# Will this change to a Trainium2 kernel pass its check?

The kernel runs 3 model parts in a row (tinystar, lstm, stablelm) on the 8 cores of one Trainium2 chip. It is written with Tile and Bass and kept as a source tree under src/, which a build step joins into one file. The check builds it, runs it in the instruction-level simulator with the race detector on, and compares the outputs with a reference. The source before the change passes.

## The change

~~~diff
--- a/src/common/norm.py
+++ b/src/common/norm.py
@@ -1,4 +1,3 @@
-from contextlib import nullcontext
 from src.common import moves
 from src.common.types import Act, Alu
 def stats(s, chunks, p, eps):
@@ -12,9 +11,8 @@
     s.dve.wait_self()
     s.dve.mark(nc.vector.tensor_scalar(p.rstd[:], p.mv[:, 1:2], eps, None, Alu.add))
     s.hand(s.dve, p.rstd, p.st, p.mv)
-def power(lanes, c, p, send=None):
-    with lanes.tc.issue_after(send.ins) if send is not None else nullcontext():
-        lanes.nc.gpsimd.tensor_tensor(p.rstd[:], p.rstd[:], c.minus_half[:], Alu.pow)
+def power(lanes, c, p):
+    lanes.nc.gpsimd.tensor_tensor(p.rstd[:], p.rstd[:], c.minus_half[:], Alu.pow)
 def centre(s, out, x, p):
     return s.dve.mark(s.lanes.nc.vector.tensor_scalar(out, x, p.mv[:, 0:1], p.rstd[:, 0:1], Alu.subtract, Alu.mult))
 def turn(s, c, bank, ps, tiles, ready):
--- a/src/duet.py
+++ b/src/duet.py
@@ -52,17 +52,26 @@
         return lambda s: self.decode.spread(s, g)
     def mixed(self, g):
         return lambda s: self.decode.mix(s, g)
+    def taken(self, half):
+        def piece(s):
+            self.decode.take(s, 2 * half)
+            self.decode.take(s, 2 * half + 1)
+            self.decode.new_weights(s, half)
+        return piece
+    def finished(self, half):
+        return lambda s: self.decode.finish(s, half)
     def pieces(self):
         low, high = (0, 1), (2, 3)
         return (
             (self.second_drive, self.pump(3), self.drive(1, low), self.turn(4)),
             (self.drive(1, high), self.own_inputs, self.columns, self.pump(3), self.drive(2, low), self.turn(2), self.decode.prepare),
             (self.product(0), self.drive(2, (2,)), self.first_rows, self.pump(2), self.drive(2, (3,)), self.turned_rows(0), self.turn(4)),
-            (self.statistics, self.pump(3), self.drive(3, low + high), self.turn(2)),
+            (self.pump(3), self.drive(3, low + high), self.turn(2)),
             (self.own_columns, self.pump(3), self.qkv(0), self.qkv(1), self.rotate),
-            (self.pump(3), self.queries, self.product(1), self.scores(0), self.scores(1), self.turned_rows(1), self.rows(0)),
-            (self.pump(3), self.rows(1), self.scores(2), self.scores(3), self.weigh(0), self.weigh(1), self.rows(2, 3), self.spread(0), self.spread(1)),
-            (self.pump(4), self.qkv(2), self.mixed(0), self.weigh(2), self.weigh(3), self.mixed(1), self.spread(2), self.spread(3), self.product(2)),
+            (self.pump(3), self.queries, self.product(1), self.scores(0), self.turned_rows(1), self.rows(0)),
+            (self.pump(3), self.product(2), self.scores(1), self.scores(2), self.rows(1), self.weigh(0), self.weigh(1), self.rows(2), self.spread(0), self.spread(1)),
+            (self.pump(4), self.scores(3), self.rows(3), self.weigh(2), self.weigh(3), self.qkv(2), self.mixed(0), self.mixed(1), self.spread(2),
+             self.taken(0), self.spread(3), self.finished(0), self.mixed(2), self.mixed(3)),
         )
     def sends(self):
         ls, sl, gather = self.ls, self.sl, self.exchange.gather
@@ -79,44 +88,30 @@
             load.small(s, self.ins, sl, self.vectors)
             self.keys.turn(s, 6)
         for n, (pieces, sends) in enumerate(zip(self.pieces(), self.sends())):
-            steps.run(lanes, arena, c, ls, n, self.exchange, pieces, sends)
             if n == 3:
-                norm.power(lanes, c, sl, self.exchange.cc.last_trigger)
+                steps.run(lanes, arena, c, ls, n, self.exchange, pieces, sends, (self.statistics,), lambda: norm.power(lanes, c, sl))
                 with Section(lanes, "centre") as s:
                     heads.turned(s, arena, c, sl)
-        self.mix()
+            else:
+                steps.run(lanes, arena, c, ls, n, self.exchange, pieces, sends)
+        with Section(lanes, "mix") as s:
+            self.taken(1)(s)
+            self.finished(1)(s)
+            self.turned_rows(2)(s)
         for half in range(2):
             self.exchange.gather(sl.mixall[half][:].rearrange("p r u b -> p r (u b)"), sl.mixt[half][:].rearrange("p u b -> p (u b)"))
+        output.run(lanes, arena, sl, 0)
+        with Section(lanes, "rows") as s:
+            self.product(3)(s)
+            self.turned_rows(3)(s)
+            s.sp.wait(s.act, s.act.n)
         self.exchange.to_first(*(outputs.rows(ls, i) for i in range(2, 4)))
+        output.run(lanes, arena, sl, 1)
         outputs.store_tokens()
         for i in range(1, 4):
             outputs.store_rows(i)
-        with Section(lanes, "warm") as s:
-            warm(s, arena, 0, self.c.ident[:], sl.w[2][:, 0:2, :], 5)
-            s.done(s.pe, sl.w[2], self.c.ident)
-        last = []
-        for half in range(2):
-            output.run(lanes, arena, sl, half)
-            rows = slice(half * 64, half * 64 + 64)
-            last.append((sl.y2all[half][rows], sl.y2[half][rows], lambda r, half=half, rows=rows: sl.y2all[half][rows, r, :]))
-        self.exchange.to_first(*last)
+        self.exchange.to_first(*((sl.y2all[half][rows], sl.y2[half][rows], lambda r, half=half, rows=rows: sl.y2all[half][rows, r, :])
+                                 for half, rows in enumerate((slice(0, 64), slice(64, 128)))))
         for half in range(2):
             outputs.store_last(sl.y2all[half], half)
-    def mix(self):
-        d = self.decode
-        with Section(self.lanes, "mix") as s:
-            d.take(s, 0)
-            d.take(s, 1)
-            d.new_weights(s, 0)
-            d.mix(s, 2)
-            d.finish(s, 0)
-            d.mix(s, 3)
-            self.turned_rows(2)(s)
-            d.take(s, 2)
-            d.take(s, 3)
-            d.new_weights(s, 1)
-            d.finish(s, 1)
-            self.product(3)(s)
-            self.turned_rows(3)(s)
-            s.sp.wait(s.dve, s.dve.n)
 
--- a/src/lstm/steps.py
+++ b/src/lstm/steps.py
@@ -1,7 +1,7 @@
 from src.common.order import Section
 from src.common.warm import warm
 from src.lstm import cell
-def run(lanes, arena, c, p, n, exchange, pieces, after):
+def run(lanes, arena, c, p, n, exchange, pieces, after, ahead=(), power=None):
     i, t = divmod(n, 2)
     with Section(lanes, f"step{n}") as s:
         s.early(s.pe, arena.pairs[i % 2])
@@ -19,10 +19,14 @@
             state = p.state[(n - 1) // 2]
             most, ready = cell.back(s, arena, p, i, t, state[:, (n - 1) % 2])
             s.hand(s.pe, state)
+        for piece in ahead:
+            piece(s)
         cell.advance(s, arena, p, i, t, most, ready)
         s.sp.wait(s.dve, s.dve.n)
         for piece in pieces:
             piece(s)
+    if power:
+        power()
     exchange.gather(p.state[i][:, t], p.send[t][:])
     for piece in after:
         piece()
~~~

## Review

The diff reorders pieces in src/duet.py and moves statistics ahead of cell.advance, so the owner of each piece matters. This read opens src/duet.py around its hunks: which piece calls which method of decode, and what do sends, first_rows, turned_rows, product and statistics do?

~~~text
$ cat -n src/duet.py | sed -n '1,80p'
1	from src.common import norm
2	from src.common.order import Section
3	from src.common.types import Act
4	from src.common.warm import warm
5	from src.lstm import cell, project, start, steps
6	from src.stablelm import attend, heads, load, output
7	class Duet:
8	    def __init__(self, lanes, arena, c, ls, sl, keys, stream, exchange, ins, vectors):
9	        self.lanes, self.arena, self.c, self.ls, self.sl, self.stream, self.exchange = lanes, arena, c, ls, sl, stream, exchange
10	        self.keys, self.decode = keys, attend.Decode(lanes.nc, arena, c, sl)
11	        self.own, self.vectors, self.ins = lanes.dma(), vectors, ins
12	    def turn(self, n):
13	        return lambda s: self.keys.turn(s, n)
14	    def pump(self, n):
15	        return lambda s: self.stream.pump(s, n)
16	    def drive(self, i, quarters, step=(0, 1)):
17	        return lambda s: cell.drive(s, self.arena, self.c, self.ls, i, quarters, step)
18	    def second_drive(self, s):
19	        self.drive(0, range(4), (1,))(s)
20	    def columns(self, s):
21	        load.columns(s, self.arena, self.c, self.sl, 4)
22	    def warm(self, n):
23	        def piece(s):
24	            warm(s, self.arena, 5, self.c.ident[:], self.ls.w_back[:, 0, :], n)
25	            s.done(s.pe, self.c.ident)
26	        return piece
27	    def own_inputs(self, s):
28	        project.own_columns(s, self.c, self.ls, s.dve)
29	    def product(self, i):
30	        return lambda s: project.product(s, self.arena, self.c, self.ls, i, 7)
31	    def turned_rows(self, i):
32	        return lambda s: project.turned(s, self.arena, self.c, self.ls, i, 7)
33	    def first_rows(self, s):
34	        project.first_rows(s, self.arena, self.c, self.ls, 6)
35	    def statistics(self, s):
36	        heads.statistics(s, self.sl)
37	    def own_columns(self, s):
38	        load.own_input(s, self.c, self.sl, self.own)
39	    def qkv(self, part):
40	        return lambda s: heads.project(s, self.arena, self.c, self.sl, part)
41	    def rotate(self, s):
42	        heads.rotate(s, self.sl)
43	    def queries(self, s):
44	        heads.spread(s, self.arena, self.c, self.sl, self.decode)
45	    def scores(self, g):
46	        return lambda s: self.decode.scores(s, g)
47	    def rows(self, *groups):
48	        return lambda s: self.decode.rows(s, *groups)
49	    def weigh(self, g):
50	        return lambda s: self.decode.weigh(s, g)
51	    def spread(self, g):
52	        return lambda s: self.decode.spread(s, g)
53	    def mixed(self, g):
54	        return lambda s: self.decode.mix(s, g)
55	    def pieces(self):
56	        low, high = (0, 1), (2, 3)
57	        return (
58	            (self.second_drive, self.pump(3), self.drive(1, low), self.turn(4)),
59	            (self.drive(1, high), self.own_inputs, self.columns, self.pump(3), self.drive(2, low), self.turn(2), self.decode.prepare),
60	            (self.product(0), self.drive(2, (2,)), self.first_rows, self.pump(2), self.drive(2, (3,)), self.turned_rows(0), self.turn(4)),
61	            (self.statistics, self.pump(3), self.drive(3, low + high), self.turn(2)),
62	            (self.own_columns, self.pump(3), self.qkv(0), self.qkv(1), self.rotate),
63	            (self.pump(3), self.queries, self.product(1), self.scores(0), self.scores(1), self.turned_rows(1), self.rows(0)),
64	            (self.pump(3), self.rows(1), self.scores(2), self.scores(3), self.weigh(0), self.weigh(1), self.rows(2, 3), self.spread(0), self.spread(1)),
65	            (self.pump(4), self.qkv(2), self.mixed(0), self.weigh(2), self.weigh(3), self.mixed(1), self.spread(2), self.spread(3), self.product(2)),
66	        )
67	    def sends(self):
68	        ls, sl, gather = self.ls, self.sl, self.exchange.gather
69	        rows = lambda i: lambda: self.exchange.to_first(self.outputs.rows(ls, i))
70	        tokens, store = lambda: self.outputs.tokens(self.exchange, ls), self.outputs
71	        return ((), (), (lambda: gather(sl.x[:], ls.first[:]),), (), (rows(0),), (), (rows(1), lambda: store.store_rows(0)), (tokens,))
72	    def run(self, outputs):
73	        self.outputs = outputs
74	        lanes, arena, c, ls, sl = self.lanes, self.arena, self.c, self.ls, self.sl
75	        start.send_inputs(ls, self.exchange)
76	        with Section(lanes, "start_state") as s:
77	            start.start_state(s, arena, c, ls)
78	            c.table(s, Act.Exp)
79	            load.small(s, self.ins, sl, self.vectors)
80	            self.keys.turn(s, 6)
~~~

Lines 30, 32 and 45 to 54 of src/duet.py map pieces to project.product, project.turned and the Decode class of src/stablelm/attend.py. Decode's take, new_weights, finish and mix are reordered by the diff. This read asks which banks and tiles each Decode method touches and what each one waits for.

~~~text
$ cat -n src/stablelm/attend.py | sed -n '1,80p'
1	from src.common import moves
2	from src.common.types import P, Act, Alu, Axis
3	from src.stablelm.config import CHUNK, E, HEADS, OWN, PARTS, PER, SCALE
4	from src.stablelm.heads import regroup
5	SCORES = MIX = (4, 5, 0, 1)
6	class Decode:
7	    def __init__(self, nc, arena, c, p):
8	        self.nc, self.arena, self.c, self.p = nc, arena, c, p
9	        self.counts = {}
10	    def note(self, s, lane, *key):
11	        self.counts.setdefault((s, *key), []).append((lane, lane.n))
12	    def follow(self, s, lane, *key):
13	        for other, n in self.counts.get((s, *key), ()):
14	            lane.wait(other, n)
15	    def prepare(self, s):
16	        for t in (self.p.qx, *self.p.px):
17	            s.dve.mark(self.nc.vector.memset(t[:], 0.0))
18	        s.done(s.dve, self.p.qx, *self.p.px)
19	    def scores(self, s, g):
20	        nc, p, bank = self.nc, self.p, SCORES[g]
21	        s.claim(s.pe, bank)
22	        ps = self.arena.bank(bank)[:, 0:P].rearrange("p (h b) -> p h b", b=PER)
23	        for keys in p.keys[PARTS * g:PARTS * (g + 1)]:
24	            s.claim(s.pe, ("turned", keys.name))
25	        self.follow(s, s.pe, "queries")
26	        for b in range(g * PER, (g + 1) * PER):
27	            keys = p.keys[b // CHUNK]
28	            for t in range(2):
29	                last = nc.tensor.matmul(ps[:, :, b % PER], lhsT=keys[:, b % CHUNK, :, t], rhs=p.qx[:, t, :, b], start=b % PER + t == 0,
30	                                        stop=b % PER + t == PER, skip_group_check=True)
31	        s.pe.mark(last)
32	        self.note(s, s.pe, "scored", g)
33	        for keys in p.keys[PARTS * g:PARTS * (g + 1)]:
34	            s.give(keys.name, s.pe)
35	        s.done(s.pe, p.qx, self.arena.pairs[bank // 2], *p.keys[PARTS * g:PARTS * (g + 1)])
36	    def turned_scores(self, g):
37	        return self.arena.bank(SCORES[g])[:, P:2 * P]
38	    def rows(self, s, *groups):
39	        p, counts = self.p, []
40	        for g in groups:
41	            self.follow(s, s.act, "scored", g)
42	            counts.append(moves.copy(s, s.act, p.scores[:, g, :], self.arena.bank(SCORES[g])[:, 0:P]))
43	            s.done(s.act, p.scores, self.arena.pairs[SCORES[g] // 2])
44	        for g, n in zip(groups, counts):
45	            s.pe.wait(s.act, n)
46	            s.pe.mark(self.nc.tensor.transpose(self.turned_scores(g), p.scores[:, g, :], self.c.ident32[:]))
47	            self.note(s, s.pe, "rows", g)
48	            s.done(s.pe, p.scores, self.arena.pairs[SCORES[g] // 2], self.c.ident32)
49	    def weigh(self, s, g):
50	        nc, p, pair = self.nc, self.p, self.arena.pairs[SCORES[g] // 2]
51	        col = lambda i: p.stat[:, i, g:g + 1]
52	        self.follow(s, s.dve, "rows", g)
53	        s.dve.mark(nc.vector.reduce_max(col(1), self.turned_scores(g), axis=Axis.X))
54	        s.dve.wait_self()
55	        n = s.dve.mark(nc.vector.tensor_scalar(col(1), col(1), col(0), -SCALE, Alu.max, Alu.mult))
56	        s.act.wait(s.dve, n)
57	        s.act.mark(nc.scalar.activation(p.weights[:, g, :], self.turned_scores(g), Act.Exp, bias=col(1), scale=SCALE, accum_out=col(3)))
58	        s.act.mark(nc.scalar.activation(col(2), col(0), Act.Exp, bias=col(1), scale=SCALE))
59	        s.give(SCORES[g], s.act)
60	        self.note(s, s.act, "weighed", g)
61	        s.done(s.dve, p.stat, pair)
62	        s.done(s.act, p.stat, p.weights, pair)
63	    def spread(self, s, g):
64	        nc, p = self.nc, self.p
65	        col = lambda i: p.stat[:, i, g:g + 1]
66	        self.follow(s, s.dve, "weighed", g)
67	        s.dve.mark(nc.vector.tensor_tensor(col(4), col(3), col(2), Alu.add))
68	        s.dve.wait_self()
69	        s.dve.mark(nc.vector.reciprocal(col(4), col(4)))
70	        s.dve.wait_self()
71	        s.dve.mark(nc.vector.tensor_scalar(p.weights[:, g, :], p.weights[:, g, :], col(4), None, Alu.mult))
72	        s.dve.mark(nc.vector.tensor_tensor(col(5), col(2), col(4), Alu.mult))
73	        s.dve.wait_self()
74	        s.dve.mark(nc.vector.transpose(p.back[:, g, :], p.weights[:, g, :]))
75	        s.dve.wait_self()
76	        src = p.back[:, g, :].rearrange("p (r s b) -> p r s b", r=2, s=2)
77	        out = p.px[g][:].rearrange("p r (h s) b -> p h r s b", s=2)
78	        s.act.wait(s.dve, s.dve.n)
79	        for h in range(HEADS):
80	            rows = slice(h * PER, (h + 1) * PER)
~~~

Lines 46 to 54 of src/duet.py send scores, rows, weigh, spread and mixed to Decode in src/stablelm/attend.py, whose later lines hold the rest of the class. This read asks how take, new_weights, mix and finish use PSUM banks, counters and waits in those lines.

~~~text
$ cat -n src/stablelm/attend.py | sed -n '81,160p'
81	            moves.copy(s, s.dve if h < 2 else s.act, out[rows, h], src[rows])
82	        for lane in (s.act, s.dve):
83	            self.note(s, lane, "spread", g)
84	            s.done(lane, p.stat, p.weights, p.back, p.px[g])
85	    def mix(self, s, g):
86	        nc, p, bank = self.nc, self.p, MIX[g]
87	        s.claim(s.pe, bank)
88	        self.follow(s, s.pe, "spread", g)
89	        ps = self.arena.bank(bank)[:, 0:8 * PER]
90	        for b in range(g * PER, (g + 1) * PER):
91	            values, at = p.values[b // CHUNK], b % PER * 8
92	            s.arrived(s.pe, values)
93	            for pair in range(2):
94	                last = nc.tensor.matmul(ps[:, at:at + 8], lhsT=values[:, b % CHUNK, pair * P:(pair + 1) * P], rhs=p.px[g][:, pair, :, b % PER],
95	                                        start=at == 0 and pair == 0, stop=b % PER == PER - 1 and pair == 1, skip_group_check=True)
96	        s.pe.mark(last)
97	        self.note(s, s.pe, "mixed", g)
98	        s.done(s.pe, p.px[g], self.arena.pairs[bank // 2], *p.values[PARTS * g:PARTS * (g + 1)])
99	    def take(self, s, g):
100	        p, pair = self.p, self.arena.pairs[MIX[g] // 2]
101	        src = self.arena.bank(MIX[g])[:, 0:8 * PER].rearrange("p (b h s) -> p s h b", h=HEADS, s=2)
102	        for t, lane in enumerate((s.act, s.dve)):
103	            rows = slice(t * E, (t + 1) * E)
104	            self.follow(s, lane, "mixed", g)
105	            moves.copy(s, lane, p.m1[rows, :, g * PER:(g + 1) * PER], src[rows, t])
106	            self.note(s, lane, "taken", g)
107	            s.give(MIX[g], lane)
108	            s.done(lane, p.m1, pair)
109	    def new_weights(self, s, half):
110	        rows = slice(half * 64, half * 64 + 64)
111	        for g in (2 * half, 2 * half + 1):
112	            self.follow(s, s.dve, "spread", g)
113	        s.dve.wait_self()
114	        s.claim(s.pe, 6)
115	        s.give(6, s.dve, regroup(s, self.p, self.arena.bank(6), self.p.stat[:, 5, :], self.p.stat[:, 6, :], half, rows))
116	    def finish(self, s, half):
117	        nc, p = self.nc, self.p
118	        rows = slice(half * 64, half * 64 + 64)
119	        for g in (2 * half, 2 * half + 1):
120	            self.follow(s, s.pe, "taken", g)
121	        s.claim(s.pe, 2 + half)
122	        ps = self.arena.bank(2 + half)[rows, 0:OWN]
123	        for h in range(HEADS):
124	            last = nc.tensor.matmul(ps[:, h * E:(h + 1) * E], lhsT=p.m1[:, h, rows], rhs=p.stack[:], start=h == 0, stop=h == 3, skip_group_check=True)
125	        n = s.pe.mark(last)
126	        heads = lambda t: t.rearrange("p (h e) -> p h e", e=E)
127	        new = heads(p.qkv[rows, 2 * OWN:])
128	        s.claim(s.dve, "qkv")
129	        s.dve.wait_self()
130	        s.dve.mark(nc.vector.tensor_tensor(heads(p.mix32[rows, :]), new, p.stat[rows, 6, :].unsqueeze(2).to_broadcast([64, HEADS, E]), Alu.mult))
131	        s.dve.wait_self()
132	        s.dve.wait(s.pe, n)
133	        n = s.dve.mark(nc.vector.tensor_tensor(p.mixb[rows, :], p.mix32[rows, :], ps, Alu.add))
134	        s.claim(s.pe, 7)
135	        s.pe.wait(s.dve, n)
136	        out = self.arena.bank16(7)[:, 0:P]
137	        n = moves.turn(s, self.c, out, [p.mixb[rows, u * P:(u + 1) * P] for u in range(2)], rows)
138	        s.give(7, s.dve, moves.copy_after(s, s.dve, p.mixt[half][:].rearrange("p u b -> p (u b)"), out, (s.pe, n)))
139	        s.done(s.pe, p.m1, p.stack, p.mixb, self.c.ident, self.arena.pairs[1], self.arena.pairs[3])
140	        s.alone(self.c, s.dve, p.mixt[half])
141	        s.done(s.dve, p.mix32, p.mixb, p.stat, p.qkv, self.arena.pairs[1], self.arena.pairs[3])
~~~

Lines 30 and 32 of src/duet.py pass product and turned_rows to src/lstm/project.py, and the diff moves product(2), product(3) and turned_rows(2). This read asks which PSUM bank and SBUF tiles product and turned share, and which waits keep them apart.

~~~text
$ cat -n src/lstm/project.py | sed -n '1,60p'
1	import concourse.bass as bass
2	from src.common import moves
3	from src.common.types import P, Act
4	from src.lstm.config import AHEAD, FT, KT, PER, SEQS
5	def own_columns(s, c, p, lane):
6	    for i, n in enumerate(AHEAD):
7	        src = p.xt[i][:].rearrange("p r (n f b) -> p n f r b", f=FT, b=PER)[:, :, bass.ds(c.pid % FT, 1)]
8	        out = p.xown[:, i:i + n, :].rearrange("p n (f r b) -> p n f r b", f=1, r=8)
9	        lane.mark((s.lanes.nc.scalar.copy if lane is s.act else s.lanes.nc.vector.tensor_copy)(out, src))
10	    s.done(lane, p.xown, *p.xt)
11	def product(s, arena, c, p, i, bank):
12	    nc = s.lanes.nc
13	    ps = arena.bank(bank)[:, 0:2 * SEQS]
14	    s.claim(s.pe, bank)
15	    for k in range(KT):
16	        nc.tensor.matmul(ps, lhsT=p.w_own[:, k, :], rhs=p.state[i][:, :, k, :], start=k == 0, stop=False)
17	    last = nc.tensor.matmul(ps, lhsT=c.ident[:], rhs=p.xown[:, 2 * i:2 * i + 2, :], start=False, stop=True)
18	    s.act.wait(s.pe, s.pe.mark(last))
19	    s.claim(s.act, "yt read")
20	    for t in range(2):
21	        out, src = p.yt[:, t, :].rearrange("p (b r) -> p r b", r=8), ps[:, t * SEQS:(t + 1) * SEQS].rearrange("p (r b) -> p r b", r=8)
22	        last = nc.scalar.activation(out, src, Act.Identity, bias=p.b_own[:, 0:1])
23	    n = s.act.mark(last)
24	    s.give(bank, s.act)
25	    s.give("yt", s.act, n)
26	    s.done(s.pe, p.w_own, p.state[i], p.xown, c.ident, arena.pairs[bank // 2])
27	    s.done(s.act, p.yt, p.b_own, arena.pairs[bank // 2])
28	def turned(s, arena, c, p, i, bank):
29	    ps = arena.bank16(bank)[0:SEQS, 0:2 * P]
30	    s.claim(s.pe, bank, "yt")
31	    n = moves.turn(s, c, ps, [p.yt[:, t, :] for t in range(2)])
32	    s.give("yt read", s.pe, n)
33	    s.give(bank, s.act, moves.copy_after(s, s.act, p.y1[i][:].rearrange("p t u -> p (t u)"), ps, (s.pe, n)))
34	    s.done(s.pe, p.yt, c.ident, arena.pairs[bank // 2])
35	    s.hand(s.act, p.y1[i])
36	    s.done(s.act, arena.pairs[bank // 2])
37	def first_rows(s, arena, c, p, bank):
38	    ps = arena.bank16(bank)[:, 0:P]
39	    s.claim(s.pe, bank, "yt")
40	    n = moves.turn(s, c, ps, [p.yt[:].rearrange("p t b -> p (t b)")[:, 0:P]])
41	    s.give(bank, s.dve, moves.copy_after(s, s.dve, p.first[:], ps, (s.pe, n)))
42	    s.done(s.pe, p.yt)
43	    s.hand(s.dve, p.first)
~~~

Attend lines 85 to 141 and project lines 11 to 36 use claims on MIX banks, banks 2 plus half, 6 and 7, and the yt keys. Line 2 of src/duet.py names src/common/order.py as the owner of Section. How do claim, give, done, hand and arrived behave within and across sections?

~~~text
$ cat -n src/common/order.py | sed -n '1,80p'
1	class Lane:
2	    def __init__(self, engine, sem):
3	        self.engine, self.sem, self.n, self.seen = engine, sem, 0, {}
4	    def mark(self, inst, by=1):
5	        inst.then_inc(self.sem, by)
6	        self.n += by
7	        return self.n
8	    def wait(self, other, n):
9	        if n > self.seen.get(other, 0):
10	            self.engine.wait_ge(other.sem, n)
11	            self.seen[other] = n
12	    def wait_self(self):
13	        self.wait(self, self.n)
14	class Lanes:
15	    def __init__(self, tc, dmas):
16	        nc = tc.nc
17	        self.tc, self.nc = tc, nc
18	        self.spare = [tc.alloc_semaphore(f"dma{i}") for i in range(dmas)]
19	        self.pe = Lane(nc.tensor, tc.alloc_semaphore("lane_pe"))
20	        self.act = Lane(nc.scalar, tc.alloc_semaphore("lane_act"))
21	        self.dve = Lane(nc.vector, tc.alloc_semaphore("lane_dve"))
22	        self.pool = Lane(nc.gpsimd, tc.alloc_semaphore("lane_pool"))
23	        self.sp = Lane(nc.sync, None)
24	        self.dmas = []
25	    def dma(self):
26	        lane = Lane(None, self.spare.pop(0))
27	        self.dmas.append(lane)
28	        return lane
29	class Section:
30	    def __init__(self, lanes, name):
31	        self.lanes, self.name, self.keys, self.credits, self.arrivals = lanes, name, {}, {}, {}
32	        self.ends, self.hands, self.banks = {}, [], {}
33	        self.pe, self.act, self.dve, self.pool, self.sp = lanes.pe, lanes.act, lanes.dve, lanes.pool, lanes.sp
34	    def _all(self):
35	        return [self.pe, self.act, self.dve, self.pool, self.sp, *self.lanes.dmas]
36	    def __enter__(self):
37	        for lane in self._all():
38	            lane.n, lane.seen = 0, {}
39	        self.guard = self.lanes.tc.tile_critical(name=self.name, done=self.keys)
40	        self.guard.__enter__()
41	        return self
42	    def done(self, lane, *tensors):
43	        self.banks.update({(lane, t.name): (lane.n, t) for t in tensors if t.name.startswith("banks")})
44	        self.ends.setdefault(lane, {}).update((t.name, t) for t in tensors if not t.name.startswith("banks"))
45	    def hand(self, lane, *tensors, skip=0):
46	        self.hands.append((lane, lane.n + skip, tensors))
47	    def alone(self, c, lane, *tensors):
48	        self.hand(lane, *tensors)
49	        lane.mark(lane.engine.copy(c.spark[:], c.minus_half[:]) if lane is self.act else lane.engine.engine_nop())
50	    def early(self, lane, *tensors):
51	        lane.engine.clobber_nop([lane.engine.lower_ap(t[:]) for t in tensors])
52	    def give(self, what, lane, n=None):
53	        self.credits.setdefault(what, []).append((lane, lane.n if n is None else n))
54	    def claim(self, lane, *what):
55	        for one in what:
56	            for other, n in self.credits.pop(one, ()):
57	                lane.wait(other, n)
58	    def arrived(self, lane, tensor):
59	        for dma, n in self.arrivals.get(tensor.name, ()):
60	            lane.wait(dma, n)
61	    def load(self, lane, out, in_, *tensors, engine=None, run=None):
62	        cap = {"max_dma_last_dim": run} if run else {}
63	        n = lane.mark((engine or self.lanes.nc.sync).dma_start(out=out, in_=in_, **cap), 16)
64	        if tensors:
65	            self.done(lane, *tensors)
66	        return n
67	    def __exit__(self, *args):
68	        if args[0] is None:
69	            for (lane, _), (n, bank) in self.banks.items():
70	                self.keys.setdefault((lane.sem, n), []).append(bank[:])
71	            for lane, n, tensors in self.hands:
72	                self.keys.setdefault((lane.sem, min(n, lane.n)), []).extend(t[:] for t in tensors)
73	            for lane in self._all():
74	                if lane.n:
75	                    self.keys.setdefault((lane.sem, lane.n), []).extend(t[:] for t in self.ends.get(lane, {}).values())
76	        return self.guard.__exit__(*args)
~~~

Section resets its counts on entry (order.py lines 36 to 41), and claim waits only on credits given in that section (lines 52 to 57). The diff makes finish(0) claim bank 2 within step 7, where pairs[i % 2] belongs to the cell. How does src/lstm/steps.py, named in the diff, order the cell, pieces and gather?

~~~text
$ cat -n src/lstm/steps.py | sed -n '1,40p'
1	from src.common.order import Section
2	from src.common.warm import warm
3	from src.lstm import cell
4	def run(lanes, arena, c, p, n, exchange, pieces, after):
5	    i, t = divmod(n, 2)
6	    with Section(lanes, f"step{n}") as s:
7	        s.early(s.pe, arena.pairs[i % 2])
8	        if n == 0:
9	            state = p.h0t
10	            cell.back(s, arena, p, 0, 0, state)
11	            warm(s, arena, 4, c.ident[:], p.w_back[:, 0, :], 8)
12	            s.done(s.pe, c.ident)
13	            cell.drive(s, arena, c, p, 0, (0, 1, 2), (0,))
14	            most = s.pe.n
15	            cell.drive(s, arena, c, p, 0, (3,), (0,))
16	            ready = s.pe.n
17	            s.done(s.pe, state)
18	        else:
19	            state = p.state[(n - 1) // 2]
20	            most, ready = cell.back(s, arena, p, i, t, state[:, (n - 1) % 2])
21	            s.hand(s.pe, state)
22	        cell.advance(s, arena, p, i, t, most, ready)
23	        s.sp.wait(s.dve, s.dve.n)
24	        for piece in pieces:
25	            piece(s)
26	    exchange.gather(p.state[i][:, t], p.send[t][:])
27	    for piece in after:
28	        piece()
~~~

steps.py lines 7 to 28 put cell.back and cell.advance before the pieces, with no give of a bank in view. Statistics of the diff enters between them, after most and ready are taken. Which banks does src/lstm/cell.py read and write in back, drive and advance, and what credit does it give for banks 2 and 3 or key qkv?

~~~text
$ cat -n src/lstm/cell.py | sed -n '1,80p'
1	from src.common.types import P, Act, Alu
2	from src.lstm.config import CELL, FORGET, FT, IN, KT, OUT, SEQS
3	def gate(arena, i, t, q, n=1):
4	    bank = t if q < OUT else 1 - t
5	    return arena.bank(2 * (i % 2) + bank)[:, q * SEQS:(q + n) * SEQS]
6	def fold(s, p):
7	    both = p.w_in[:, 0:2, :]
8	    s.dve.mark(s.lanes.nc.vector.tensor_tensor(both, both, p.w_in[:, FT:KT, :], Alu.add))
9	    s.hand(s.dve, p.w_in)
10	def drive(s, arena, c, p, i, quarters, steps=(0, 1)):
11	    nc = s.lanes.nc
12	    s.claim(s.pe, ("gates", i % 2))
13	    opens = lambda q, t: i > 0 and (q == IN if len(steps) == 2 else t == 0 and q in (IN, OUT))
14	    for q in quarters:
15	        for t in steps:
16	            out = gate(arena, i, t, q)
17	            for k in range(FT):
18	                nc.tensor.matmul(out, lhsT=p.w_in[:, k, q * P:(q + 1) * P], rhs=p.inputs(2 * i + t, k), start=opens(q, t) and k == 0, stop=False,
19	                                 skip_group_check=True)
20	            last = nc.tensor.matmul(out, lhsT=p.b_in[:, q * P:(q + 1) * P], rhs=c.ones[:, 0:SEQS], start=False, stop=False, skip_group_check=True)
21	    s.pe.mark(last)
22	    s.done(s.pe, p.w_in, p.b_in, *(p.xt[min(2 * i + t, 1)] for t in steps), c.ones, arena.pairs[i % 2])
23	def back(s, arena, p, i, t, state):
24	    nc, counts = s.lanes.nc, []
25	    for q in range(4):
26	        for k in range(KT):
27	            last = nc.tensor.matmul(gate(arena, i, t, q), lhsT=p.w_back[:, k, q * P:(q + 1) * P], rhs=state[:, k, :],
28	                                    start=i + t == 0 and q in (IN, OUT) and k == 0, stop=k == KT - 1, skip_group_check=True)
29	            if q >= CELL and k == KT - 1:
30	                counts.append(s.pe.mark(last))
31	    s.done(s.pe, p.w_back, arena.pairs[i % 2])
32	    s.give(p.w_back.name, s.pe)
33	    return counts
34	def advance(s, arena, p, i, t, most, ready):
35	    nc = s.lanes.nc
36	    old, new = p.cell[t], p.cell[1 - t]
37	    flat = p.gate[:].rearrange("p q b -> p (q b)")
38	    s.act.wait(s.pe, most)
39	    half = s.act.mark(nc.scalar.activation(flat[:, 0:CELL * SEQS], gate(arena, i, t, IN, 2), Act.Tanh, scale=0.5))
40	    tan = s.act.mark(nc.scalar.activation(p.gate[:, CELL, :], gate(arena, i, t, CELL), Act.Tanh))
41	    s.dve.wait(s.act, half)
42	    s.dve.mark(nc.vector.scalar_tensor_tensor(p.prod[:, 1, :], p.gate[:, FORGET, :], 1.0, old[:], Alu.add, Alu.mult))
43	    s.dve.wait(s.act, tan)
44	    s.dve.mark(nc.vector.scalar_tensor_tensor(p.prod[:, 0, :], p.gate[:, IN, :], 1.0, p.gate[:, CELL, :], Alu.add, Alu.mult))
45	    s.dve.wait_self()
46	    n = s.dve.mark(nc.vector.tensor_tensor(p.prod[:, 1, :], p.prod[:, 0, :], p.prod[:, 1, :], Alu.add))
47	    s.act.wait(s.pe, ready)
48	    out = s.act.mark(nc.scalar.activation(p.gate[:, OUT, :], gate(arena, i, t, OUT), Act.Tanh, scale=0.5))
49	    s.give(("gates", i % 2), s.act, out)
50	    s.done(s.act, arena.pairs[i % 2])
51	    s.act.wait(s.dve, n)
52	    n = s.act.mark(nc.scalar.activation(p.prod[:, 0, :], p.prod[:, 1, :], Act.Tanh, scale=0.5))
53	    s.dve.wait_self()
54	    s.dve.mark(nc.vector.tensor_scalar(new[:], p.prod[:, 1, :], 0.5, None, Alu.mult))
55	    s.dve.wait(s.act, out)
56	    s.dve.mark(nc.vector.tensor_scalar(p.gate[:, OUT, :], p.gate[:, OUT, :], 0.5, 0.5, Alu.mult, Alu.add))
57	    s.dve.wait(s.act, n)
58	    s.dve.wait_self()
59	    s.hand(s.act, p.gate, p.prod)
60	    s.dve.mark(nc.vector.tensor_tensor(p.send[t][:], p.gate[:, OUT, :], p.prod[:, 0, :], Alu.mult))
61	    s.hand(s.dve, p.send[t])
62	    s.hand(s.dve, p.gate, p.prod, *p.cell, skip=1)
~~~

cell.py line 48 ends act reads of bank 2 before the act copies whose taken counts finish(0) waits on, attend.py lines 102 to 121, so that reuse is ordered; no qkv credit is there. new_weights(0) now precedes spread(3). Who names stat, mixt, y2 and rstd?

~~~text
$ grep -rnE 'def (regroup|statistics|project|turned|rotate|spread|pump|run|gather|to_first)\b|stat\b|mixt|mixb|mix32|mixall|y2\b|rstd|"qkv"|\.m1\b|stack\b|give\(|claim\(' src/stablelm
src/stablelm/output.py:4:def run(lanes, arena, p, half):
src/stablelm/output.py:11:            last = nc.tensor.matmul(ps, lhsT=p.mixall[half][:, k // 2, k % 2, :], rhs=p.w_o[:, k, :], start=k == 0, stop=k == KT - 1)
src/stablelm/output.py:14:        s.dve.mark(nc.vector.tensor_tensor(p.y2[half][rows, :], p.xown[rows, :], ps, Alu.add))
src/stablelm/output.py:15:        s.done(s.pe, p.w_o, p.mixall[half], arena.pairs[1])
src/stablelm/output.py:16:        s.done(s.dve, p.y2[half], p.xown, arena.pairs[1])
src/stablelm/plan.py:13:        self.stack = const.take("sl_stack", [P, OWN // HEADS], BF16)
src/stablelm/plan.py:29:        self.rstd = early.take("sl_rstd", [P, 1], F32)
src/stablelm/plan.py:30:        self.stat = early.take("sl_stat", [P, 8, GROUPS], F32)
src/stablelm/plan.py:49:        self.m1 = late.take("sl_m1", [P, HEADS, P], BF16)
src/stablelm/plan.py:50:        self.mix32 = late.take("sl_mix32", [P, OWN], F32)
src/stablelm/plan.py:51:        self.mixb = late.take("sl_mixb", [P, OWN], BF16)
src/stablelm/plan.py:52:        self.mixt = [late.take(f"sl_mixt{i}", [P, 2, P // 2], BF16) for i in range(2)]
src/stablelm/plan.py:53:        self.y2 = [late.take(f"sl_y2{i}", [P, OWN], BF16) for i in range(2)]
src/stablelm/plan.py:55:        self.mixall = [late.take(f"sl_mixall{i}", [P, 8, 2, P // 2], BF16) for i in range(2)]
src/stablelm/attend.py:21:        s.claim(s.pe, bank)
src/stablelm/attend.py:24:            s.claim(s.pe, ("turned", keys.name))
src/stablelm/attend.py:34:            s.give(keys.name, s.pe)
src/stablelm/attend.py:51:        col = lambda i: p.stat[:, i, g:g + 1]
src/stablelm/attend.py:59:        s.give(SCORES[g], s.act)
src/stablelm/attend.py:61:        s.done(s.dve, p.stat, pair)
src/stablelm/attend.py:62:        s.done(s.act, p.stat, p.weights, pair)
src/stablelm/attend.py:63:    def spread(self, s, g):
src/stablelm/attend.py:65:        col = lambda i: p.stat[:, i, g:g + 1]
src/stablelm/attend.py:84:            s.done(lane, p.stat, p.weights, p.back, p.px[g])
src/stablelm/attend.py:87:        s.claim(s.pe, bank)
src/stablelm/attend.py:105:            moves.copy(s, lane, p.m1[rows, :, g * PER:(g + 1) * PER], src[rows, t])
src/stablelm/attend.py:107:            s.give(MIX[g], lane)
src/stablelm/attend.py:108:            s.done(lane, p.m1, pair)
src/stablelm/attend.py:114:        s.claim(s.pe, 6)
src/stablelm/attend.py:115:        s.give(6, s.dve, regroup(s, self.p, self.arena.bank(6), self.p.stat[:, 5, :], self.p.stat[:, 6, :], half, rows))
src/stablelm/attend.py:121:        s.claim(s.pe, 2 + half)
src/stablelm/attend.py:124:            last = nc.tensor.matmul(ps[:, h * E:(h + 1) * E], lhsT=p.m1[:, h, rows], rhs=p.stack[:], start=h == 0, stop=h == 3, skip_group_check=True)
src/stablelm/attend.py:128:        s.claim(s.dve, "qkv")
src/stablelm/attend.py:130:        s.dve.mark(nc.vector.tensor_tensor(heads(p.mix32[rows, :]), new, p.stat[rows, 6, :].unsqueeze(2).to_broadcast([64, HEADS, E]), Alu.mult))
src/stablelm/attend.py:133:        n = s.dve.mark(nc.vector.tensor_tensor(p.mixb[rows, :], p.mix32[rows, :], ps, Alu.add))
src/stablelm/attend.py:134:        s.claim(s.pe, 7)
src/stablelm/attend.py:137:        n = moves.turn(s, self.c, out, [p.mixb[rows, u * P:(u + 1) * P] for u in range(2)], rows)
src/stablelm/attend.py:138:        s.give(7, s.dve, moves.copy_after(s, s.dve, p.mixt[half][:].rearrange("p u b -> p (u b)"), out, (s.pe, n)))
src/stablelm/attend.py:139:        s.done(s.pe, p.m1, p.stack, p.mixb, self.c.ident, self.arena.pairs[1], self.arena.pairs[3])
src/stablelm/attend.py:140:        s.alone(self.c, s.dve, p.mixt[half])
(66 lines in all)
~~~

The grep was cut at 40 of its lines, without heads.py, and placed m1, mix32, mixb, mixt and y2 at plan.py lines 49 to 53 in an area called late. take and finish of half 0 now write m1, mix32, mixb and mixt0 in step 7. Where does src/stablelm/plan.py put late, early and the keys, and which tiles share those bytes?

~~~text
$ cat -n src/stablelm/plan.py | sed -n '1,75p'
1	from src.common.types import BF16, F32, P
2	from src.stablelm.config import BATCH, CHUNK, GROUPS, HALF, HEADS, KT, OWN, PER, ROT, RUN
3	KB = 1024
4	VALUES = (("ring", 45 * KB), ("ring", 18 * KB), ("ring", 27 * KB), ("ring", 36 * KB), ("raw", 0), ("ring", 0), ("keys", 0), ("keys", 8 * KB))
5	class Plan:
6	    def __init__(self, arena):
7	        const = arena.region("const", skip=14 * KB + 512)
8	        self.rows = const.take("sl_rows", [2 * KT, P], BF16)
9	        self.vec = const.take("sl_vec", [P, 2 * KT], F32)
10	        self.bias = const.take("sl_bias", [P, 3 * OWN], BF16)
11	        self.cs16 = const.take("sl_cs16", [P, 4, ROT], BF16)
12	        self.cs = const.take("sl_cs", [P, 4, ROT], F32)
13	        self.stack = const.take("sl_stack", [P, OWN // HEADS], BF16)
14	        self.place = const.take("sl_place", [P, PER], F32)
15	        self.quarter = const.take("sl_quarter", [P, GROUPS], F32)
16	        self.w = [arena.region("ring", skip=skip * KB).take(f"sl_w{n}", [P, KT, OWN], BF16) for n, skip in (("q", 0), ("k", 9), ("v", 54))]
17	        self.w_o = arena.region("ring", skip=9 * KB).take("sl_w_o", [P, KT, OWN], BF16)
18	        keys = arena.region("keys")
19	        self.keys = [keys.take(f"sl_k{i}", [P, CHUNK, P, 2], BF16) for i in range(BATCH // CHUNK)]
20	        keys = arena.region("keys", skip=P)
21	        self.raw = [keys.take(f"sl_raw{i}", [P, CHUNK, RUN], BF16) for i in range(BATCH // CHUNK)]
22	        places = [(name, skip + at) for name, skip in VALUES for at in (0, 4 * KB)]
23	        self.values = [arena.region(name, skip=skip).take(f"sl_v{i}", [P, CHUNK, RUN], BF16) for i, (name, skip) in enumerate(places)]
24	        early = arena.region("act")
25	        self.x = early.take("sl_x", [P, 8, P], BF16)
26	        self.xown = early.take("sl_xown", [P, OWN], BF16)
27	        self.st = early.take("sl_st", [P, 2, 6], F32)
28	        self.mv = early.take("sl_mv", [P, 2], F32)
29	        self.rstd = early.take("sl_rstd", [P, 1], F32)
30	        self.stat = early.take("sl_stat", [P, 8, GROUPS], F32)
31	        self.ht = arena.region("act", skip=26112).take("sl_ht", [P, KT, P], BF16)
32	        early = arena.region("act", skip=26112 + 4 * KB)
33	        self.qkv = early.take("sl_qkv", [P, 3 * OWN], F32)
34	        self.rot = early.take("sl_rot", [P, 2, 8 * 2 * ROT], F32)
35	        self.qd = early.take("sl_qd", [P, OWN], BF16)
36	        self.qx = early.take("sl_qx", [P, 2, HEADS, BATCH], BF16)
37	        assert early.at <= arena.region("act", skip=36 * KB).at
38	        late = arena.region("act", skip=8 * KB)
39	        self.y2all = [late.take(f"sl_y2all{i}", [P, 8, OWN], BF16) for i in range(2)]
40	        self.xn = arena.region("act", skip=43904).take("sl_xn", [P, HALF], BF16)
41	        dead = arena.region("const", skip=2 * KB)
42	        self.scores = dead.take("sl_scores", [P, GROUPS, P], F32)
43	        self.back = dead.take("sl_back", [P, GROUPS, P], BF16)
44	        self.weights = dead.take("sl_weights", [P, GROUPS, P], BF16)
45	        self.px = [dead.take(f"sl_px{g}", [P, 2, 8, PER], BF16) for g in range(GROUPS)]
46	        self.conv = dead.take("sl_conv", [P, 2, P], F32)
47	        assert dead.at <= arena.region("const", skip=11 * KB).at
48	        late = arena.region("act", skip=16 * KB)
49	        self.m1 = late.take("sl_m1", [P, HEADS, P], BF16)
50	        self.mix32 = late.take("sl_mix32", [P, OWN], F32)
51	        self.mixb = late.take("sl_mixb", [P, OWN], BF16)
52	        self.mixt = [late.take(f"sl_mixt{i}", [P, 2, P // 2], BF16) for i in range(2)]
53	        self.y2 = [late.take(f"sl_y2{i}", [P, OWN], BF16) for i in range(2)]
54	        late = arena.region("act", skip=3 * KB)
55	        self.mixall = [late.take(f"sl_mixall{i}", [P, 8, 2, P // 2], BF16) for i in range(2)]
~~~

plan.py lines 48 to 53 put m1, mix32, mixb, mixt and y2 from act offset 16 KB on, and lines 38 to 39 put y2all at 8 KB; take and finish of half 0 now write from 16 KB on in step 7. Which LSTM tiles share the act region at 16 to 20 KB?

~~~text
$ grep -rnE 'take\(f?"(l|[^s"]|s[^l])|region\("?act|def (region|pump|regroup|take)\b|arrivals|Stream\b' src
src/duet.py:14:    def pump(self, n):
src/tinystar/start.py:31:    gap = arena.region("act", skip=36 * 1024).take("gap", [P, 2 * P], F32)
src/tinystar/plan.py:6:        act = arena.region("act")
src/tinystar/plan.py:7:        self.x = [act.take(f"ts_x{h}", [P, part.stop - part.start], F32) for h, part in enumerate(PARTS)]
src/tinystar/plan.py:8:        self.kvall = [act.take("ts_kvall0", [P, 8, P], BF16)]
src/tinystar/plan.py:10:        self.wkv = [act.take("ts_wkv0", [P, KT, P], BF16)]
src/tinystar/plan.py:11:        act = arena.region("act", skip=12 * 1024)
src/tinystar/plan.py:12:        self.kvall.append(act.take("ts_kvall1", [P, 8, P], BF16))
src/tinystar/plan.py:14:        self.wkv.append(act.take("ts_wkv1", [P, KT, P], BF16))
src/tinystar/plan.py:15:        self.xn = act.take("ts_xn", [P, D], BF16)
src/tinystar/plan.py:16:        self.ht = act.take("ts_ht", [P, KT, P], BF16)
src/tinystar/plan.py:17:        self.qt = act.take("ts_qt", [P, GROUPS, 512], BF16)
src/tinystar/plan.py:18:        self.kt = act.take("ts_kt", [P, JT, P], BF16)
src/tinystar/plan.py:19:        self.kv = act.take("ts_kv", [P, P], BF16)
src/tinystar/plan.py:20:        self.vrow = act.take("ts_vrow", [P, JT, P], BF16)
src/tinystar/plan.py:21:        self.vt = act.take("ts_vt", [P, JT, E + 2], BF16)
src/tinystar/plan.py:22:        self.st = act.take("ts_st", [P, 2, 6], F32)
src/tinystar/plan.py:23:        self.mv = act.take("ts_mv", [P, 2], F32)
src/tinystar/plan.py:24:        self.rstd = act.take("ts_rstd", [P, 1], F32)
src/tinystar/plan.py:25:        self.top = act.take("ts_top", [P, 12], BF16)
src/tinystar/plan.py:27:        self.pt = [act.take(f"ts_pt{i}", [P, 512], BF16) for i in range(4)]
src/tinystar/plan.py:30:        self.inv = act.take("ts_inv", [P, 4], F32)
src/tinystar/plan.py:31:        self.quotient = act.take("ts_quotient", [P, 4, E], BF16)
src/tinystar/plan.py:32:        self.mix = act.take("ts_mix", [P, KT, P], BF16)
src/tinystar/plan.py:33:        self.hid = act.take("ts_hid", [P, 2, UT, P], BF16)
src/tinystar/plan.py:34:        self.tokens = arena.region("act", skip=37 * 1024).take("ts_tokens", [P, D], BF16)
src/tinystar/plan.py:36:        self.mask = const.take("ts_mask", [P, 2 * P], BF16)
src/tinystar/plan.py:37:        late = arena.region("act", skip=43904)
src/tinystar/plan.py:39:        self.maskt = late.take("ts_maskt", [P, 2, P], BF16)
src/tinystar/plan.py:40:        self.rows = [const.take(f"ts_rows{l}", [P, 2 * D], BF16) for l in range(LAYERS)]
src/tinystar/plan.py:41:        self.vrows = [const.take(f"ts_vrows{l}", [VECTORS - B_Q, P], BF16) for l in range(LAYERS)]
src/tinystar/plan.py:42:        self.vec16 = [const.take(f"ts_vec16{l}", [P, G_M], BF16) for l in range(LAYERS)]
src/tinystar/plan.py:43:        self.other16 = [const.take(f"ts_other16{l}", [P, B_Q - G_M], BF16) for l in range(LAYERS)]
src/tinystar/plan.py:44:        self.vec = [const.take(f"ts_vec{l}", [P, VECTORS], F32) for l in range(LAYERS)]
src/tinystar/plan.py:46:        self.slots = Slots([ring.take(f"ts_w{i}", [P, 6, D], BF16) for i in range(7)])
src/schedule.py:5:from src.common.stream import RING, Stream, split
src/schedule.py:41:    stream = Stream(lanes)
src/common/arena.py:15:    def take(self, name, shape, dtype):
src/common/arena.py:31:    def region(self, name, skip=0):
src/common/stream.py:26:    def take(self):
(85 lines in all)
~~~

That grep was cut at 40 of 85 lines, showed no act tile of src/lstm and no regroup, but pointed to src/common/arena.py and stream.py. Besides src/stablelm/plan.py the LSTM plan must decide the bytes; m1 begins at act 16 KB and y2 ends the list. What does src/lstm/plan.py, sibling of project.py, place there?

~~~text
$ cat -n src/lstm/plan.py | sed -n '1,60p'
1	from src.common.types import BF16, F32, P
2	from src.lstm.config import AHEAD, FT, HID, KT, PER, SEQS, STEPS
3	class Plan:
4	    def inputs(self, n, k):
5	        src = self.xt[0] if n == 0 else self.xt[1]
6	        return src[:].rearrange("p r (n f b) -> p n f r b", f=FT, b=PER)[:, max(n - 1, 0), k]
7	    def __init__(self, arena):
8	        early = arena.region("act", skip=3072)
9	        self.xt = [early.take(f"ls_xt{i}", [P, 8, n * FT * PER], BF16) for i, n in enumerate(AHEAD)]
10	        act = arena.region("act", skip=12 * 1024)
11	        self.state = [act.take(f"ls_state{i}", [P, 2, KT, SEQS], BF16) for i in range(4)]
12	        h0t = act.at
13	        self.h0t = act.take("ls_h0t", [P, KT, SEQS], BF16)
14	        self.xown = arena.place("ls_xown", [P, STEPS, SEQS], BF16, h0t)
15	        act = arena.region("act", skip=36 * 1024)
16	        self.send = [act.take(f"ls_send{i}", [P, SEQS], BF16) for i in range(2)]
17	        self.cell = [act.take(f"ls_cell{i}", [P, SEQS], F32) for i in range(2)]
18	        self.gate = act.take("ls_gate", [P, 4, SEQS], F32)
19	        self.prod = act.take("ls_prod", [P, 2, SEQS], F32)
20	        self.xsend = act.take("ls_xsend", [P, STEPS, FT, PER], BF16)
21	        self.yt = act.take("ls_yt", [P, 2, SEQS], BF16)
22	        self.y1 = [act.take(f"ls_y1{i}", [SEQS, 2, P], BF16) for i in range(4)]
23	        self.y0 = arena.region("act", skip=46080).take("y0", [P, FT * P], BF16)
24	        const = arena.region("const", skip=11 * 1024)
25	        self.w_own = const.take("ls_w_own", [P, KT, P], BF16)
26	        self.b_in = const.take("ls_b_in", [P, 4 * P], BF16)
27	        self.b_own = const.take("ls_b_own", [P, 1], F32)
28	        raw = arena.region("raw")
29	        self.w_in = raw.take("ls_w_in", [P, KT, 4 * P], BF16)
30	        self.w_back = raw.take("ls_w_back", [P, KT, 4 * P], BF16)
31	        keys = arena.region("keys", skip=60 * 1024 + P)
32	        self.h0 = [keys.take(f"ls_h0{i}", [SEQS, HID // 2], BF16) for i in range(2)]
33	        late = arena.region("ring", skip=62 * 1024)
34	        self.c0 = late.take("ls_c0", [SEQS, P], BF16)
35	        self.b_row = late.take("ls_b_row", [1, P], BF16)
36	        self.first = late.take("ls_first", [P, P], BF16)
~~~

plan.py lines 10 to 14 fix the state order: four state tiles from act 12 KB, then xown at the end of state 3. SEQS was not read; 96 makes the tile ends meet at 26112 and 43904. Where are arrivals recorded?

~~~text
$ grep -rnE 'arrivals|def (regroup|project)\b|\.conv\b|p\.quarter|p\.place\b|"qkv"|regroup\(|\bpart\b|give\(bank|bank\(6|source\[|src\[:, [a-z]|bank = [0-9(]|claim\(s\.pe, (bank|6|7)' src
src/duet.py:39:    def qkv(self, part):
src/duet.py:40:        return lambda s: heads.project(s, self.arena, self.c, self.sl, part)
src/tinystar/start.py:43:        norm.stats(s, [p.tokens[:, part] for part in PARTS], p, EPS)
src/tinystar/start.py:44:        for part, x in zip(PARTS, p.x):
src/tinystar/start.py:45:            moves.copy(s, s.act, x[:], p.tokens[:, part])
src/tinystar/project.py:8:    ready = max(norm.centre(s, p.xn[:, part], x[:], p) for part, x in zip(PARTS, p.x))
src/tinystar/plan.py:7:        self.x = [act.take(f"ts_x{h}", [P, part.stop - part.start], F32) for h, part in enumerate(PARTS)]
src/tinystar/plan.py:29:        self.part, self.partx = (arena.place(f"ts_{name}", [P, D], BF16, pt + at) for name, at in (("part", 0), ("partx", 2048)))
src/tinystar/ffn.py:8:def chain(s, out, lhs, weights, part, ready, stop):
src/tinystar/ffn.py:13:        last = s.lanes.nc.tensor.matmul(out, lhsT=lhs[:, k, :], rhs=weights[k // 6][:, k % 6, part], start=k == 0, stop=stop and k == n - 1)
src/tinystar/ffn.py:16:    part = PARTS[h]
src/tinystar/ffn.py:17:    out, bias = arena.bank(2 + h)[:, 0:part.stop - part.start], p.rows[l][:, row + part.start:row + part.stop]
src/tinystar/ffn.py:18:    chain(s, out, lhs, weights, part, ready, False)
src/tinystar/ffn.py:22:    for h, (part, n) in enumerate(zip(PARTS, ends)):
src/tinystar/ffn.py:24:        out = arena.bank(2 + h)[:, 0:part.stop - part.start]
src/tinystar/ffn.py:25:        counts.append(s.dve.mark(nc.vector.tensor_tensor(p.x[h][:] if y is None else y[:, part], p.x[h][:], out, Alu.add)))
src/tinystar/ffn.py:59:        out = arena.bank(6 + h)[:, 0:cols.stop - cols.start]
src/tinystar/ffn.py:61:        moves.copy_after(s, lane, p.part[:, cols], out, (s.pe, n))
src/tinystar/ffn.py:62:        s.hand(lane, p.part)
src/tinystar/ffn.py:97:    exchange.to_peer(p.partx[:], p.part[:])
src/tinystar/ffn.py:101:        ends = [s.pe.mark(lanes.nc.tensor.matmul(arena.bank(2 + h)[:, 0:part.stop - part.start], lhsT=c.ident[:], rhs=p.partx[:, part], start=False,
src/tinystar/ffn.py:102:                                                 stop=True)) for h, part in enumerate(PARTS)]
src/tinystar/attend.py:36:        bank = (LATER if g else FIRST)[m]
src/tinystar/attend.py:100:        ps = self.arena.bank(6 + g % 2).rearrange("p (m n) -> p m n", n=P)
src/common/norm.py:21:    s.claim(s.pe, bank)
src/common/warm.py:2:    s.claim(s.pe, bank)
src/common/stream.py:44:            s.arrivals.setdefault(load.tensor.name, []).append((lane, lane.n))
src/common/order.py:31:        self.lanes, self.name, self.keys, self.credits, self.arrivals = lanes, name, {}, {}, {}
src/common/order.py:59:        for dma, n in self.arrivals.get(tensor.name, ()):
src/lstm/project.py:14:    s.claim(s.pe, bank)
src/lstm/project.py:24:    s.give(bank, s.act)
src/lstm/project.py:30:    s.claim(s.pe, bank, "yt")
src/lstm/project.py:33:    s.give(bank, s.act, moves.copy_after(s, s.act, p.y1[i][:].rearrange("p t u -> p (t u)"), ps, (s.pe, n)))
src/lstm/project.py:39:    s.claim(s.pe, bank, "yt")
src/lstm/project.py:41:    s.give(bank, s.dve, moves.copy_after(s, s.dve, p.first[:], ps, (s.pe, n)))
src/stablelm/plan.py:46:        self.conv = dead.take("sl_conv", [P, 2, P], F32)
src/stablelm/attend.py:21:        s.claim(s.pe, bank)
src/stablelm/attend.py:87:        s.claim(s.pe, bank)
src/stablelm/attend.py:114:        s.claim(s.pe, 6)
src/stablelm/attend.py:115:        s.give(6, s.dve, regroup(s, self.p, self.arena.bank(6), self.p.stat[:, 5, :], self.p.stat[:, 6, :], half, rows))
(60 lines in all)
~~~

The last grep was cut at 40 of 60 lines: stream.py line 44 records arrivals and attend.py line 115 calls regroup, but it did not show regroup's columns, the bank project gives or the giver of qkv. These stay open, as do SEQS and the lanes of the stream. Does the check accept the changed kernel?

## Verdict

1. The diff moves product(2) to step 6, scores(3), take, new_weights and finish of half 0 and mix(2), mix(3) into step 7, product(3) behind the first output, and statistics ahead of cell.advance.
2. Weightiest: lstm/plan.py 10-14 against stablelm/plan.py 48-53. With SEQS 96 (inferred), state 1 is 15360-18432, state 2 18432-21504, state 3 from 21504. m1 starts at 16384, mixb likely at 18432. Old product(2) read state 2 in step 7, before the mix section. Now it reads in step 6. Its matmuls are issued on PE ahead of those of finish, and the mixb write waits on finish's later PE count (attend.py 125, 132-133), so it comes out ordered. State 3 lies clear for product(3).
3. Bank 2: cell.py 48 reads it on act, before take's act copies; finish waits on their counts (attend.py 106, 119-121). Closed.
4. mix(2) claims bank 0 from weigh(2) (attend.py 56-59, 87); spread is followed at 88. Closed. At 92 PE waits for the loads of the values tiles recorded in the section (stream.py 44); whether their lanes are shared stays open.
5. Bank 7 and yt pass between sections through done (project.py 26-36). How Tile orders them was not read; likely sound.
6. rstd: power follows the section; hand precedes the gather. Likely sound.
7. Open: regroup before spread(3), the bank of qkv(2), and the giver of qkv. Claims at attend.py 114 and 128 and the group loop at 111 make them likely safe.

Forecast: passes.

## The check

~~~text
tile_stack_tinystar_lstm_stablelm.py: 35 modules, 1679 lines
Relative error of output 0 in the simulator: 4.565e-03
Relative error of output 1 in the simulator: 4.891e-03
Relative error of output 2 in the simulator: 5.973e-03
1 passed
~~~

## What the pass rests on

The check passed, with errors of at most 5.973e-03, which does not say why and left regroup, qkv's bank and the lanes unshown. The second grep pointed to src/common/arena.py lines 15 and 31 for take and region. Does the arena make overlapping tiles separate slots, or one memory under several names?

~~~text
$ cat -n src/common/arena.py | sed -n '1,60p'
1	from src.common.types import BF16, F32, P, U8
2	KB = 1024
3	SIZES = {F32: 4, BF16: 2, U8: 1}
4	REGIONS = {
5	    "const": (0, 17 * KB),
6	    "act": (17 * KB, 47616),
7	    "ring": (17 * KB + 47616, 63 * KB),
8	    "raw": (80 * KB + 47616, 16 * KB),
9	    "keys": (96 * KB + 47616, 64 * KB + 128),
10	}
11	END = 160 * KB + 47616 + 128
12	class Region:
13	    def __init__(self, arena, name, start, size):
14	        self.arena, self.name, self.at, self.end = arena, name, start, start + size
15	    def take(self, name, shape, dtype):
16	        size = SIZES[dtype]
17	        for n in shape[1:]:
18	            size *= n
19	        at = self.at
20	        self.at += -(-size // 32) * 32
21	        assert self.at <= self.end, f"{name} ends {self.at - self.end} bytes behind region {self.name}"
22	        return self.arena.place(name, shape, dtype, at)
23	class Arena:
24	    def __init__(self, nc):
25	        self.nc = nc
26	        self.base = -(-nc.sbuf_base // 32) * 32
27	        self.slab = nc.alloc_sbuf_tensor("arena", [P, END + 32], U8)
28	        self.pairs = [nc.alloc_psum_tensor(f"banks{2 * i}{2 * i + 1}", [P, 1024], F32) for i in range(4)]
29	    def place(self, name, shape, dtype, at):
30	        return self.nc.alloc_sbuf_tensor_at(name, list(shape), dtype, offset=self.base + at)
31	    def region(self, name, skip=0):
32	        start, size = REGIONS[name]
33	        return Region(self, name, start + skip, size - skip)
34	    def bank(self, i, n=1):
35	        first = i % 2 * 512
36	        return self.pairs[i // 2][:, first:first + 512 * n]
37	    def bank16(self, i, n=1):
38	        return self.bank(i, n).bitcast(BF16)
~~~

The arena is one slab, and place in arena.py lines 29 to 30 makes tensors at fixed offsets under several names, so overlaps have no slots there. The overlap of mixb with state 2 still rests on SEQS and KT, imported in src/lstm/plan.py line 2. What values does src/lstm/config.py give them?

~~~text
$ cat -n src/lstm/config.py | sed -n '1,30p'
1	STEPS, SEQS, HID = 8, 96, 1024
2	KT = HID // 128
3	FT = 6
4	FIRST_I, PER = 32, 12
5	IN, FORGET, CELL, OUT = range(4)
6	AHEAD = (1, STEPS - 1)
~~~

The same overlap rests on the sizes of m1, mix32 and mixb in src/stablelm/plan.py lines 49 to 51, which come from HEADS and OWN, imported there in line 2. What values does src/stablelm/config.py give HEADS and OWN?

~~~text
$ cat -n src/stablelm/config.py | sed -n '1,30p'
1	BATCH, D, HEADS, E, PAST = 128, 2048, 4, 64, 128
2	HALF = D // 2
3	KT = D // 128
4	OWN = HEADS * E
5	RUN = 4 * E
6	GROUPS, PER = 4, 32
7	CHUNK = 8
8	PARTS = PER // CHUNK
9	ROT = 8
10	EPS = 1e-6
11	SCALE = 0.125
~~~

The configs give SEQS 96, KT 8, HEADS 4, OWN 256, so each state tile takes 3072 bytes (2 * 8 * 96 * 2) and state 2 starts at 12288 + 2 * 3072 = 18432; mixb starts at 16384 + 1024 + 1024 = 18432 too. What does the check report if product(2) returns to the end of step 7, behind finished(0)?

The place of product(2) in step 6 keeps its reads of ls_state2 ahead of finished(0) of step 7. finish writes sl_mixb, 512 bytes from act offset 18432, where ls_state2 also begins, and sl_mixt0 behind it. With product(2) back at the end of step 7, its first matmul reads state 2 after those writes. PE waits for the mixb write before the transposes, so the order is fixed and no race is expected, but some of the bytes read are those of sl_mixb. The kernel should fail with a bad read on ls_state2.

~~~diff
--- a/src/duet.py
+++ b/src/duet.py
@@ -69,9 +69,9 @@
             (self.pump(3), self.drive(3, low + high), self.turn(2)),
             (self.own_columns, self.pump(3), self.qkv(0), self.qkv(1), self.rotate),
             (self.pump(3), self.queries, self.product(1), self.scores(0), self.turned_rows(1), self.rows(0)),
-            (self.pump(3), self.product(2), self.scores(1), self.scores(2), self.rows(1), self.weigh(0), self.weigh(1), self.rows(2), self.spread(0), self.spread(1)),
+            (self.pump(3), self.scores(1), self.scores(2), self.rows(1), self.weigh(0), self.weigh(1), self.rows(2), self.spread(0), self.spread(1)),
             (self.pump(4), self.scores(3), self.rows(3), self.weigh(2), self.weigh(3), self.qkv(2), self.mixed(0), self.mixed(1), self.spread(2),
-             self.taken(0), self.spread(3), self.finished(0), self.mixed(2), self.mixed(3)),
+             self.taken(0), self.spread(3), self.finished(0), self.mixed(2), self.mixed(3), self.product(2)),
         )
     def sends(self):
         ls, sl, gather = self.ls, self.sl, self.exchange.gather
~~~

Likely a bad read: the build should pass, and the simulator should stop at a PE matmul of product(2) reading ls_state2, with a message that its bytes are potentially conflicting with a write through sl_mixb.

~~~text
tile_stack_tinystar_lstm_stablelm.py: 35 modules, 1679 lines
E   concourse.bass_interp.WorkerFailure: Worker process crashed during simulation: 1 (exit code 1), 2 (exit code 1), 3 (exit code 1), 4 (exit code 1), 5 (exit code 1), 6 (exit code 1), 7 (exit code 1), 8 (exit code 1)
E   Worker 1 raised RuntimeError: Attempt to read data for sbuf tensor timed_kernel/ls_state2_147 (id: 60) accessed memory that's potentially conflicting with
E     - timed_kernel/sl_mixb_258 (debug: Some(OpDebugInfo(OpDebugInfoData { op_name: None, tensorizer_id: None, filename: Some("tile_stack_tinystar_lstm_stablelm.py"), lineno: Some(40), bass_funcname: Some("common_arena__Arena.place"), kernel_name: Some("test_tile_stack_tinystar_lstm_stablelm:timed_kernel"), 
E    [len(self.mem_ids) = 185]
E   caused by RuntimeError: in instruction I-4743: OpDebugInfo(OpDebugInfoData { op_name: None, tensorizer_id: None, filename: Some("tile_stack_tinystar_lstm_stablelm.py"), lineno: Some(385), bass_funcname: Some("lstm_project__product"), kernel_name: Some("test_tile_stack_tinystar_lstm_stablelm:timed_kernel"), 
E   (The other workers' errors are in this exception's `raised`, and on stderr.)
1 failed
~~~

## Why

In src/duet.py the changed kernel runs product(2) in step 6, ahead of finished(0) in step 7. By the plan and config files of src/stablelm and src/lstm, sl_mixb and ls_state2 both begin at act offset 18432, and finish(0) writes sl_mixb. With product(2) put back at the end of step 7, behind finished(0), worker 1 raised an error in lstm_project__product: its read of ls_state2 was potentially conflicting with sl_mixb. That run bears out the placement of product(2). The runs do not isolate the other moves, such as statistics, the reuse of bank 2, or new_weights(0) ahead of spread(3). In these runs, the kernel held where product(2) read ls_state2 before finish(0) wrote sl_mixb over its first bytes, and failed where it read afterwards.

Read before the verdict: src/duet.py:1-80, src/stablelm/attend.py:1-80, src/stablelm/attend.py:81-160, src/lstm/project.py:1-60, src/common/order.py:1-80, src/lstm/steps.py:1-40, src/lstm/cell.py:1-80, src/stablelm/plan.py:1-75, src/lstm/plan.py:1-60.
